# Will this change to a Trainium2 kernel pass its check?

The kernel runs 3 model parts in a row (dino, conformer, roberta) on the 8 cores of one Trainium2 chip. It is written with Tile and Bass and kept as a source tree under src/, which a build step joins into one file. The check builds it, runs it in the instruction-level simulator with the race detector on, and compares the outputs with a reference. The source before the change passes.

## The change

~~~diff
--- a/src/common/exchange.py
+++ b/src/common/exchange.py
@@ -79,8 +79,10 @@
         )
     def _arrival(self, transfer, count):
         self.cc.wait_inc(self.sems[transfer.sem], count, acquire=transfer.acquire)
-    def arrived(self, transfer):
-        self._arrival(transfer, transfer.counts[0])
+    def arrived(self, *transfers):
+        counts = [sum(t.counts[rank] for t in transfers) for rank in range(CORES)]
+        assert len({t.sem for t in transfers}) == 1 and len(set(counts)) == 1, counts
+        self._arrival(transfers[0], counts[0])
     def sent(self, name, srcs, block=False):
         counts = self.leaving.pop(name)
         wait = lambda n: self.cc.wait_inc(self.sems[name], n, acquire_for_writing=srcs, block_collective=block)
--- a/src/conformer/config.py
+++ b/src/conformer/config.py
@@ -14,7 +14,6 @@
 HANDED = ((0, 512), (512, D))
 PLAIN_TURN = ((1, False), (1, True), (2, False), (2, True), (2, False))
 SHARED_TURN = ((1, False), (1, True), (2, True), (2, False), (1, False), (1, True))
-FIRST_TURN = ((2, False), (6, False))
 CONV_TURN = tuple((n, True) for n in (1, 1, 2, 3, 1))
 def input_shard_spec() -> dict[str, tuple]:
     die = ("core_b", "hbm")
--- a/src/conformer/mlp_1.py
+++ b/src/conformer/mlp_1.py
@@ -2,20 +2,15 @@
 from src.common.norm import SQRT
 from src.common.stream import STEADY
 from src.common.turns import of_tile
-from src.conformer.config import FIRST_TURN, D, NT, TAPS
+from src.conformer.config import PLAIN_TURN, D, NT, TAPS
 from src.conformer.mlp import Mlp
-from src.conformer.norm import SummedMoments, counted, keep_warm, turn_of
+from src.conformer.norm import keep_warm, turn_of
 def mlp_1(c, beside):
     nc = c.nc
     with c.areas["mlp"] as c.ph:
-        c.prog.preload(ACTF.Sqrt)
         c.turn_block(0)
-        keep_warm(c, 20)
-        c.m = counted(c, c.xs[0])
-        c.m.invert(SQRT)
         mlp = c.mlp = Mlp(c, "f1", c.f1up, c.f1down, "b_f1up")
-        sums = SummedMoments(c, c.xs[1])
-        c.stream.upto(c.wo.loads[3], behind=sums.last, depth=STEADY)
+        c.stream.upto(c.wo.loads[3], behind=c.m.last, depth=STEADY)
         beside()
         c.diag = c.areas["taps"].tile([P, TAPS * NT, P], BF16, "diag")
         turns = {}
@@ -29,20 +24,17 @@
             for k in range(NT):
                 turns[j].read(k, act and k >= 4)
         own, partner = mlp.up_begin(0), mlp.up_begin(1)
-        turn(0, c.m).in_step(of_tile(c.xs[0]), FIRST_TURN)
+        turn(0, c.m).in_step(of_tile(c.xs[0]), PLAIN_TURN)
         own.by_k(0, 1, 2, 3)
-        normed(1, sums.take())
+        normed(1, c.inputs.finish(1))
         turned(1)
-        second = counted(c, c.xs[2])
-        second.invert(SQRT)
-        normed(2, second)
+        normed(2, c.inputs.finish(2))
         for sums, k in ((partner, 0), (partner, 1), (partner, 2), (own, 4), (partner, 3), (own, 5), (partner, 4)):
             sums.by_k(k)
-        third = counted(c, c.xs[3])
+        third = c.inputs.finish(3)
         turned(2)
         for sums, k in ((own, 6), (partner, 5), (own, 7), (partner, 6), (partner, 7)):
             sums.by_k(k)
-        third.invert(SQRT)
         normed(3, third)
         c.turn_block(2)
         c.prog.preload(ACTF.Silu)
@@ -65,5 +57,5 @@
         save_rest()
         c.stream.upto(c.wo, depth=STEADY)
         c.exchange.sent("p_sent", mlp.parts, block=True)
-    c.areas["x_in"].end()
+    c.x_in.lease.end()
 
--- a/src/conformer/norm.py
+++ b/src/conformer/norm.py
@@ -1,33 +1,19 @@
 from src.common.matmul import add_rows
 from src.common.names import ACTF, ALU, BF16, P
-from src.common.norm import Moments
+from src.common.norm import SQRT, Moments
 from src.common.turns import Turn
 from src.conformer.config import D, EPS
 def moments(c, chunks=2):
     return Moments(c.prog, c.areas["work"], chunks, EPS)
-def counted(c, x):
-    m = moments(c)
-    m.count(*(x[:, i * 512 : (i + 1) * 512] for i in range(2)))
-    m.aggregate()
-    return m
-class SummedMoments(Moments):
-    def __init__(self, c, x):
-        super().__init__(c.prog, c.areas["work"], 2, EPS)
-        nc, self.x = self.nc, x
-        self.sums, minus = self.small("sums", width=2, bufs=1), self.small("minus", width=2, bufs=1)
-        junk = c.ph.tile([P, D], BF16, "junk")
-        for i, (func, scale) in enumerate(((ACTF.Square, D**-0.5), (ACTF.Identity, 1.0 / D))):
-            bias, total = minus[:, i : i + 1], self.sums[:, i : i + 1]
-            nc.scalar.mul(bias, x[:, 0:1], -scale)
-            self.last = nc.scalar.activation(junk[:], x[:], func, bias=bias, scale=scale, accum_out=total)
-    def take(self):
-        nc, square, mean = self.nc, self.sums[:, 0:1], self.sums[:, 1:2]
-        minus_var, self.mean = self.small("minus_var", bufs=1), self.small("mean", bufs=1)
-        nc.vector.scalar_tensor_tensor(minus_var, mean, mean, square, op0=ALU.mult, op1=ALU.subtract)
-        self.root(minus_var, scale=-1.0)
-        nc.vector.tensor_tensor(self.mean, mean, self.x[:, 0:1], op=ALU.add)
-        self.invert_root()
-        return self
+class InputMoments:
+    def __init__(self, c):
+        self.c, self.of = c, [moments(c) for _ in c.xs]
+    def count(self, i, *slots):
+        for j in slots:
+            self.of[j].count(self.c.xs[j][:].rearrange("p (s a b) -> p a s b", s=2, a=2)[:, i])
+    def finish(self, j):
+        self.count(1, j)
+        return self.of[j].finish(SQRT)
 def turn_of(c, name, m, gain, shift, dst_of, func=ACTF.Identity):
     rows = c.areas["rows"].tile([P, D], BF16, f"rows_{name}", tag="rows")
     affine = lambda k: (c.vec(gain, k), c.vec(shift, k))
--- a/src/conformer/plan.py
+++ b/src/conformer/plan.py
@@ -9,7 +9,6 @@
 AREAS = (
     Area("parameters", 9, whole=True),
     Area("keep", 35, whole=True),
-    Area("x_in", 8),
     Area("work", 1, whole=True),
     Area("rows", 4, bufs=2),
     Area("taps", 18),
@@ -25,10 +24,14 @@
     ("b_q", "b_k", "g_a", "b_a", "g_c", "b_c", "b_pw1", "g_dw", "b_dw"),
     ("b_f1up", "g_f2", "b_f2", "b_f2up", "taps"),
 )
+class Input:
+    def __init__(self, prog):
+        self.lease = prog.arena.areas("conformer", Area("x_in", 2 * SLOTS))["x_in"]
+        self.tiles = [self.lease.tile([P, D], BF16, f"x_{j}") for j in range(SLOTS)]
 class Conformer(Layer):
-    def __init__(self, prog, ins, out, x_home):
+    def __init__(self, prog, ins, out, x_in):
         super().__init__(prog, "conformer", AREAS, ins, out)
-        self.x_home = x_home
+        self.x_in, self.xs = x_in, x_in.tiles
         self.diagonals = 0
         self.plan_loads()
     def plan_loads(self):
@@ -50,8 +53,7 @@
         rotary = fill("rotary", rot, *((rot[:, i, :], ins[n][:, :]) for i, n in enumerate(("cos", "sin"))))
         return [*self.vec.loads(area), rotary, self.along.load(area)]
     def place(self):
-        keep, x_in = self.areas["keep"], self.areas["x_in"]
-        self.xs = [x_in.tile([P, D], BF16, f"x_{j}") for j in range(SLOTS)]
+        keep = self.areas["keep"]
         self.h = [keep.tile([P, NT, P], BF16, f"h{j}") for j in range(SLOTS)]
         self.part = {j: keep.tile([P, 2, 512], BF16, f"part{j}") for j in (1, 2, 3)}
         self.q_recv, self.k_recv, self.v_recv, self.mix_recv = (
--- a/src/conformer/traffic.py
+++ b/src/conformer/traffic.py
@@ -1,7 +1,7 @@
 from src.common.exchange import Transfer
 from src.common.home import HOME_SENT
 from src.common.names import CORES, P
-from src.conformer.config import D, HALO_TILES, HANDED, SLOTS
+from src.conformer.config import HALO_TILES, HANDED
 _PARTS = tuple(f"p{j}{half}" for j in (1, 2, 3) for half in range(2))
 QUERY_STEPS = ((0,), (1,), (2,), (3, 4), (5, 6, 7))
 EARLY = (
@@ -18,11 +18,6 @@
 def open_late(c, next_x):
     recv = [t[:] for t in (*c.halo_recv, *c.h[1:], *c.part.values())]
     c.exchange.open([*recv, next_x[:, 1, :], c.home.landed], LATE)
-def load_x(c):
-    low, high, whole = slice(0, D // 2), slice(D // 2, D), slice(0, D)
-    parts = ((0, low), (0, high), *((j, whole) for j in range(1, SLOTS)))
-    rows = lambda core: slice(core * P, (core + 1) * P)
-    c.x_home.read(lambda landed, rank: [(c.xs[j][:, cols], landed[rows(rank ^ j), cols]) for j, cols in parts])
 def slot(j):
     return (j + 1) % CORES
 def share_tokens(c):
--- a/src/dino/down.py
+++ b/src/dino/down.py
@@ -1,6 +1,6 @@
 from src.common.matmul import accumulate, turn_tiles
 from src.common.names import ALU, BF16, F32, P
-from src.dino.config import FT, G, TG, TL
+from src.dino.config import FT, G, KN, TG, TL
 from src.dino.plan import OUT_CHUNKS
 from src.dino.traffic import hand_over, send_home
 AHEAD = 5
@@ -26,7 +26,7 @@
         halves = [(i, 0) for i in range(AHEAD)] + [(i, 1) for i in range(AHEAD)]
         halves += [(i, half) for i in range(AHEAD, len(todo)) for half in (0, 1)]
         def leave(i):
-            c, (m, _) = todo[i]
+            c, (m, part) = todo[i]
             m0, n, _ = OUT_CHUNKS[c]
             if m == m0:
                 turned[c] = turned_ps.tile([TG, G, 512], BF16, "turned")
@@ -34,7 +34,9 @@
             y = ys.pop(i)
             turn_tiles(k.nc, to, lambda g: y[:, g * TG : (g + 1) * TG], k.consts.ident[:], range(G))
             if m == m0 + n - 1:
-                k.nc.scalar.copy(k.rows[c][:], turned[c][:, :, 0 : n * P])
+                run = int(m0 >= KN)
+                rows = k.rows[part, run][:, :, (m0 - KN * run) * P : (m0 + n - KN * run) * P]
+                k.nc.scalar.copy(rows, turned[c][:, :, 0 : n * P])
                 hand_over(k, c)
         for i, half in halves:
             item = todo[i][1]
@@ -48,7 +50,7 @@
                 ready.append(i)
                 beside(i)
         leave(ready.pop(0))
-    send_home(k)
+    send_home(k, 1)
     k.w_down.end()
     k.areas["mlp"].end()
     k.areas["keep"].end()
--- a/src/dino/plan.py
+++ b/src/dino/plan.py
@@ -112,5 +112,6 @@
         self.hid, self.hid_got = (mlp.tile([P, 2, FT, TL], BF16, n) for n in ("hid", "hid_got"))
         self.x2h = mlp.tile([P, 2, KH, TL], F32, "x2h")
         self.down_cols = mlp.tile([P, 2, KH], F32, "down_cols")
-        self.rows = [mlp.tile([TG, G, n * P], BF16, f"rows{c}") for c, (_, n, _) in enumerate(OUT_CHUNKS)]
+        runs = enumerate((KN, KH - KN))
+        self.rows = {(part, i): mlp.tile([TG, G, n * P], BF16, f"rows{part}{i}") for i, n in runs for part in (0, 1)}
 
--- a/src/dino/traffic.py
+++ b/src/dino/traffic.py
@@ -1,17 +1,18 @@
 from src.common.exchange import Transfer
 from src.common.home import HOME_SENT
 from src.common.names import CORES, DIE, P
-from src.dino.config import G, KH, KN, NC, NEXT_T, TG, output_tile
+from src.dino.config import G, KH, KN, NC, NEXT_D, NEXT_T, TG, output_tile
 from src.dino.plan import FPC, NFC, OUT_CHUNKS
 ATTENTION = (*(f"h{c}" for c in range(NC)), "gotA", "gotB")
 MLP = (
-    "ln2_0", "ln2_1", *(f"hid{c}" for c in range(NFC)), "x2", "rows", HOME_SENT,
-    *(f"next{c}" for c, (m0, _, _) in enumerate(OUT_CHUNKS) if m0 < KN),
+    "ln2_0", "ln2_1", *(f"hid{c}" for c in range(NFC)), "x2", "rows0", "rows1", HOME_SENT,
+    *(f"next{m0}" for m0 in sorted({m0 for m0, _, _ in OUT_CHUNKS if m0 < KN})),
 )
 def open_attention(k):
     k.exchange.open([k.h[:], k.gotA[:], k.gotB[:]], ATTENTION)
-def open_mlp(k):
-    k.exchange.open([k.h2all[:], k.hid_got[:], k.x2h[:], k.home.landed], MLP)
+def open_mlp(k, next_x):
+    k.next_x, k.handed = next_x, {}
+    k.exchange.open([k.h2all[:], k.hid_got[:], k.x2h[:], *(t[:] for t in next_x), k.home.landed], MLP)
 def to_pair(k, sem, *copies):
     k.exchange.go(Transfer.across(sem, 1, *copies))
 def exchange_heads(k):
@@ -32,24 +33,43 @@
     to_pair(k, "x2", run(0), run(1))
 def first_run(rank, part):
     return 8 * (rank % 2 ^ part) + G * (rank // 2)
-def place(c, landed, rank):
+def pieces(first):
+    out = []
+    for g in range(G):
+        start = (first + g) * TG
+        at, end = start, min(start + TG, NEXT_T)
+        while at < end:
+            stop = min(end, (at // P + 1) * P)
+            out.append((at // P, at % P, stop - at, g, at - start))
+            at = stop
+    return out
+def hand_over(k, c):
     m0, n, part = OUT_CHUNKS[c]
-    first, col = first_run(rank, part), output_tile(m0, rank % 2)
-    runs = landed.rearrange("(s p) n -> p s n", p=TG)
-    return runs[:, first : first + G, col * P : (col + n) * P]
-def readers(c, rank):
-    m0, _, part = OUT_CHUNKS[c]
-    first, middle = first_run(rank, part), NEXT_T // 2 // TG
-    of_die = (first <= middle + 1, first + G > middle)
-    return [core for core in range(CORES) if m0 < KN and of_die[core // DIE]]
-def hand_over(k, c):
-    if OUT_CHUNKS[c][0] < KN:
-        copies = lambda landed, rank: [(to, place(c, landed, rank), k.rows[c][:]) for to in readers(c, rank)]
-        k.exchange.go(k.home.transfer(f"next{c}", copies))
-def send_home(k):
+    if m0 >= KN:
+        return
+    rows = k.rows[part, 0]
+    def sends(rank):
+        col, out = output_tile(m0, rank % 2) * P, []
+        for tile, row, count, g, at in pieces(first_run(rank, part)):
+            src = rows[at : at + count, g, m0 * P : (m0 + n) * P]
+            for core in range(tile - tile % DIE, tile - tile % DIE + DIE):
+                dst = k.next_x[core ^ tile][row : row + count, col : col + n * P]
+                out.append((core ^ tile, (core, dst, src)))
+        return [copy for _, copy in sorted(out, key=lambda x: x[0])]
+    cols = [slice(lo + m0 * P, lo + (m0 + n) * P) for lo in range(0, NEXT_D, KN * P)]
+    t = Transfer(f"next{m0}", sends, [x[:, c] for x in k.next_x for c in cols], half=True, sent=HOME_SENT)
+    k.exchange.go(t, announce=False)
+    k.handed.setdefault(m0, []).append(t)
+def arrived(k, m0):
+    k.exchange.arrived(*k.handed[m0])
+def send_home(k, i):
+    m, n, _ = output_runs(0)[i]
     def copies(landed, rank):
-        missing = [c for c in range(len(OUT_CHUNKS)) if 0 not in readers(c, rank)]
-        return [(0, place(c, landed, rank), k.rows[c][:]) for c in missing]
-    k.exchange.go(k.home.transfer("rows", copies))
-    k.exchange.sent(HOME_SENT, [t[:] for t in k.rows], block=True)
+        runs = landed.rearrange("(s p) n -> p s n", p=TG)
+        col = output_tile(m, rank % 2) * P
+        first = [first_run(rank, part) for part in range(2)]
+        return [(0, runs[:, at : at + G, col : col + n * P], k.rows[part, i][:]) for part, at in enumerate(first)]
+    k.exchange.go(k.home.transfer(f"rows{i}", copies))
+    if i:
+        k.exchange.sent(HOME_SENT, [t[:] for t in k.rows.values()], block=True)
 
--- a/src/schedule.py
+++ b/src/schedule.py
@@ -1,19 +1,21 @@
 import contextlib
+from src.common.names import ACTF
 from src.common.program import Program
 from src.common.stream import EASY, STEADY
 from src.conformer.attention import attention
 from src.conformer.conv import convolution
 from src.conformer.mlp_1 import mlp_1
 from src.conformer.mlp_2 import mlp_2
-from src.conformer.plan import Conformer
-from src.conformer.traffic import load_x, open_early, open_late
+from src.conformer.norm import InputMoments
+from src.conformer.plan import Conformer, Input
+from src.conformer.traffic import open_early, open_late
 from src.dino.attention import attend
 from src.dino.down import mlp_down
 from src.dino.gate_up import rest_of_hidden
 from src.dino.ln2 import oproj_ln2_gate_up
 from src.dino.plan import Dino
 from src.dino.start import ln1_and_qk
-from src.dino.traffic import open_attention, open_mlp
+from src.dino.traffic import arrived, open_attention, open_mlp, send_home
 from src.roberta.plan import Roberta
 from src.roberta.stages import layers
 from src.roberta.start import prepare
@@ -35,18 +37,30 @@
         ln1_and_qk(k)
         attend(k)
         k.place_mlp()
-        open_mlp(k)
+        x_in = Input(self.prog)
+        open_mlp(k, x_in.tiles)
         oproj_ln2_gate_up(k)
         rest_of_hidden(k)
-        self.conformer = Conformer(self.prog, self.ins[1], self.outs[1], self.dino.home)
+        self.conformer = Conformer(self.prog, self.ins[1], self.outs[1], x_in)
         self.conformer.place()
         self.conformer.make_constants()
         self.stream.upto(self.conformer.f1up, depth=EASY)
         mlp_down(k, self.beside_down)
     def beside_down(self, i):
-        if i == 8:
-            load_x(self.conformer)
+        c = self.conformer
+        if i == 5:
             self.prog.read_sides(self.prog.nc.scalar)
+            self.prog.preload(ACTF.Sqrt)
+        elif i == 7:
+            c.inputs = InputMoments(c)
+            arrived(self.dino, 0)
+            c.inputs.count(0, 0, 1)
+        elif i == 8:
+            c.inputs.count(0, 2, 3)
+        elif i == 10:
+            send_home(self.dino, 0)
+            arrived(self.dino, 2)
+            c.m = c.inputs.finish(0)
     def run_conformer(self):
         c = self.conformer
         self.backlog.add(self.dino.home)
~~~

## Review

The change hands the dino outputs straight into the conformer input tiles of all eight cores instead of through the home buffer. This look at src/dino/plan.py asks for the areas and OUT_CHUNKS.

~~~text
$ cat -n src/dino/plan.py | sed -n '1,80p'
1	import concourse.bass as bass
2	from src.common.arena import Area
3	from src.common.names import BF16, CORES, F32, P
4	from src.common.program import Layer
5	from src.common.stream import Load, Weight, fill, weight
6	from src.common.vectors import ColumnVectors, lone_row, rows_of
7	from src.dino.config import CHUNKS, COL_V, D, E, FH, FT, G, H, HD, KH, KN, KT, NC, NT, T, TG, TL
8	AREAS = (
9	    Area("keep", 13, whole=True),
10	    Area("x_in", 23),
11	    Area("ln1", 14),
12	    Area("attention", 74),
13	    Area("exps", 12),
14	    Area("exact", 22),
15	    Area("mlp", 48),
16	    Area("ln2", 6),
17	    Area("gates", 4, bufs=3),
18	    Area("down", 1, bufs=3),
19	    Area("turned_ps", banks=2),
20	    Area("qk_ps", banks=6, bufs=2),
21	    Area("attention_ps", banks=8),
22	    Area("mlp_ps", banks=8),
23	    Area("down_ps", banks=5, bufs=5),
24	    Area("rows_ps", banks=2, bufs=2),
25	)
26	FC = 512
27	NFC = FH // FC
28	FPC = FC // P
29	DR = 4
30	VW = E + 2
31	OUT_CHUNKS = ((0, 2, 0), (0, 2, 1), (2, 2, 0), (2, 2, 1), (4, 2, 0), (4, 2, 1))
32	WIDE = ("b_o", "ls_a", "g_m", "b_m", "b_down", "ls_m", "b_gate", "b_up")
33	class Dino(Layer):
34	    def __init__(self, prog, ins, out):
35	        super().__init__(prog, "dino", AREAS, ins, out)
36	        self.plan_loads()
37	    def plan_loads(self):
38	        x_in, ins, keep = self.areas["x_in"], self.ins, self.areas["keep"]
39	        packed = lambda name: weight(f"dino_{name}", ins[name], KT, packed=True)
40	        self.raw_q, self.raw_k, self.raw_v = packed("w_q"), packed("w_k"), packed("w_v")
41	        self.xt = [x_in.tile([P, D], BF16, f"xt{c}") for c in range(NC)]
42	        chunk = lambda c, i, n: fill(f"dino_x{c}", self.xt[c], (self.xt[c][0:n], ins["x"][i : i + n, :]))
43	        x = self.x_loads = [chunk(c, i, n) for c, (i, n) in enumerate(CHUNKS)]
44	        row = lambda name: ins[name][:]
45	        self.ln1_row, ln1_row = lone_row("ln1_row", x_in, [row("g_a"), row("b_a")], D)
46	        self.bias_row, bias_row = lone_row("bias_row", x_in, [row("b_q"), row("b_k"), row("b_v")], HD)
47	        self.vec = ColumnVectors(self.nc, "dino", {name: rows_of(ins[name]) for name in WIDE})
48	        self.vec_load = self.vec.load(keep)
49	        self.stream.plan(x[0], ln1_row, self.raw_q, x[1], bias_row, self.raw_k, *x[2:], self.raw_v, self.vec_load)
50	    def plan_late_loads(self):
51	        rank = self.prog.rank
52	        self.w_o = self._w_o()
53	        self.w_down = self._w_down(self.nc.sync.snap(rank % 2))
54	        self.gate, self.up = ([self._gate_up(name, c) for c in range(NFC)] for name in ("w_gate", "w_up"))
55	        rows = self.ins["x"][bass.ds(rank // 2 * TL, TL), :].rearrange("(g p) d -> p g d", g=G)
56	        own_x = fill("own_x", self.own_x, (self.own_x[:], rows))
57	        scale = fill("ls_row", self.ls_row, (self.ls_row[:], self.ins["ls_a"][:].partition_broadcast(P)))
58	        pairs = [w for pair in zip(self.gate, self.up) for w in pair]
59	        self.stream.plan(own_x, scale, *self.w_o, *pairs, self.w_down)
60	    def _gate_up(self, name, c):
61	        return weight(f"dino_{name}{c}", self.ins[name][:, c * FC : (c + 1) * FC], 3)
62	    def _w_o(self):
63	        w = self.ins["w_o"]
64	        third = w[:, :].rearrange("(m two s) n -> two s m n", s=HD, two=2)[:, P:HD]
65	        def thirds(m):
66	            return lambda t: [(t[i * E : (i + 1) * E], third[i, :, m : m + 2, :]) for i in range(2)]
67	        both = lambda r: lambda t: [(t[:, 0], w[r * HD : r * HD + P, :])]
68	        slots = [Load(f"w_oA{r}", [P, 1, D], both(r)) for r in range(CORES)]
69	        pairs = [Load(f"w_oB{m}", [P, 2, D], thirds(m)) for m in (0, 2)]
70	        return [*slots, *pairs]
71	    def _w_down(self, side):
72	        w, loads = self.ins["w_down"], []
73	        near, far = KN * P, (KH - KN) * P
74	        for i in range(2 * FT // DR):
75	            half, row = divmod(i * DR * P, FH)
76	            rows = bass.ds((side if half == 0 else 1 - side) * FH + row, DR * P)
77	            def copies(t, rows=rows):
78	                part = lambda first, n: w[rows, bass.ds(first + side * n, n)].rearrange("(j p) n -> p j n", p=P)
79	                return [(t[:, :, 0:near], part(0, near)), (t[:, :, near : near + far], part(2 * near, far))]
80	            loads.append(Load(f"w_down{i}", [P, DR, KH * P], copies))
~~~

This look at src/dino/down.py asks in which order chunks leave, and where beside(i) runs relative to hand_over.

~~~text
$ cat -n src/dino/down.py | sed -n '1,60p'
1	from src.common.matmul import accumulate, turn_tiles
2	from src.common.names import ALU, BF16, F32, P
3	from src.dino.config import FT, G, TG, TL
4	from src.dino.plan import OUT_CHUNKS
5	from src.dino.traffic import hand_over, send_home
6	AHEAD = 5
7	def down(k, item, acc, half):
8	    m, part = item
9	    w_of = lambda f: k.w_down(half * FT + f, m * P, P)
10	    h_of = lambda f: (k.hid if half == 0 else k.hid_got)[:, part, f, :]
11	    accumulate(k.nc, acc, w_of, h_of, range(FT), first=half == 0, last=half == 1)
12	def finish_tile(k, item, acc, lease):
13	    m, part = item
14	    y = lease.tile([P, TL], BF16, "y")
15	    scale, residual = k.down_cols[:, 0, m : m + 1], k.x2h[:, part, m, :]
16	    k.nc.vector.scalar_tensor_tensor(out=y[:], in0=acc, scalar=scale, in1=residual, op0=ALU.mult, op1=ALU.add)
17	    return y
18	def mlp_down(k, beside):
19	    with (
20	        k.areas["down"] as lease,
21	        k.areas["down_ps"] as ps,
22	        k.areas["rows_ps"] as turned_ps,
23	    ):
24	        todo = [(c, (m, part)) for c, (m0, n, part) in enumerate(OUT_CHUNKS) for m in range(m0, m0 + n)]
25	        accs, ys, turned, ready = {}, {}, {}, []
26	        halves = [(i, 0) for i in range(AHEAD)] + [(i, 1) for i in range(AHEAD)]
27	        halves += [(i, half) for i in range(AHEAD, len(todo)) for half in (0, 1)]
28	        def leave(i):
29	            c, (m, _) = todo[i]
30	            m0, n, _ = OUT_CHUNKS[c]
31	            if m == m0:
32	                turned[c] = turned_ps.tile([TG, G, 512], BF16, "turned")
33	            to = lambda g: turned[c][:, g, (m - m0) * P : (m - m0 + 1) * P]
34	            y = ys.pop(i)
35	            turn_tiles(k.nc, to, lambda g: y[:, g * TG : (g + 1) * TG], k.consts.ident[:], range(G))
36	            if m == m0 + n - 1:
37	                k.nc.scalar.copy(k.rows[c][:], turned[c][:, :, 0 : n * P])
38	                hand_over(k, c)
39	        for i, half in halves:
40	            item = todo[i][1]
41	            if half == 0:
42	                accs[i] = ps.tile([P, 512], F32, "down")[:, 0:TL]
43	            down(k, item, accs[i], half)
44	            if ready:
45	                leave(ready.pop(0))
46	            if half == 1:
47	                ys[i] = finish_tile(k, item, accs.pop(i), lease)
48	                ready.append(i)
49	                beside(i)
50	        leave(ready.pop(0))
51	    send_home(k)
52	    k.w_down.end()
53	    k.areas["mlp"].end()
54	    k.areas["keep"].end()
~~~

This look at src/schedule.py asks for the order of places and opens around the dino and conformer stages.

~~~text
$ cat -n src/schedule.py | sed -n '1,80p'
1	import contextlib
2	from src.common.program import Program
3	from src.common.stream import EASY, STEADY
4	from src.conformer.attention import attention
5	from src.conformer.conv import convolution
6	from src.conformer.mlp_1 import mlp_1
7	from src.conformer.mlp_2 import mlp_2
8	from src.conformer.plan import Conformer
9	from src.conformer.traffic import load_x, open_early, open_late
10	from src.dino.attention import attend
11	from src.dino.down import mlp_down
12	from src.dino.gate_up import rest_of_hidden
13	from src.dino.ln2 import oproj_ln2_gate_up
14	from src.dino.plan import Dino
15	from src.dino.start import ln1_and_qk
16	from src.dino.traffic import open_attention, open_mlp
17	from src.roberta.plan import Roberta
18	from src.roberta.stages import layers
19	from src.roberta.start import prepare
20	def run(tc, ins, outs):
21	    with contextlib.ExitStack() as stack:
22	        schedule = Schedule(Program(tc, stack), ins, outs)
23	        with tc.manual_schedule():
24	            schedule.run_dino()
25	            schedule.run_conformer()
26	            schedule.run_roberta()
27	class Schedule:
28	    def __init__(self, prog, ins, outs):
29	        self.prog, self.ins, self.outs = prog, ins, outs
30	        self.stream, self.backlog = prog.stream, prog.backlog
31	    def run_dino(self):
32	        k = self.dino = Dino(self.prog, self.ins[0], self.outs[0])
33	        k.place_attention()
34	        open_attention(k)
35	        ln1_and_qk(k)
36	        attend(k)
37	        k.place_mlp()
38	        open_mlp(k)
39	        oproj_ln2_gate_up(k)
40	        rest_of_hidden(k)
41	        self.conformer = Conformer(self.prog, self.ins[1], self.outs[1], self.dino.home)
42	        self.conformer.place()
43	        self.conformer.make_constants()
44	        self.stream.upto(self.conformer.f1up, depth=EASY)
45	        mlp_down(k, self.beside_down)
46	    def beside_down(self, i):
47	        if i == 8:
48	            load_x(self.conformer)
49	            self.prog.read_sides(self.prog.nc.scalar)
50	    def run_conformer(self):
51	        c = self.conformer
52	        self.backlog.add(self.dino.home)
53	        open_early(c)
54	        mlp_1(c, lambda: self.backlog.run(3))
55	        attention(c, lambda: self.backlog.run(3))
56	        self.roberta = Roberta(self.prog, self.ins[2], self.outs[2])
57	        open_late(c, self.roberta.x_in)
58	        convolution(c)
59	        mlp_2(c, self.roberta.x_in, self.beside_mlp_2)
60	        self.backlog.add(c.home)
61	    def beside_mlp_2(self, what):
62	        if what == "up":
63	            self.stream.upto(self.roberta.w[0, "w_q"], depth=EASY)
64	            prepare(self.roberta)
65	        elif what == "down":
66	            self.stream.upto(self.roberta.w[0, "w_o"], depth=EASY)
67	        elif what == "rows":
68	            self.stream.upto(self.roberta.w[0, "w_up"].loads[4], depth=STEADY)
69	    def run_roberta(self):
70	        layers(self.roberta, self.backlog.rest)
~~~

OUT_CHUNKS gives six chunks of two column blocks. Hazards named: four Moments live in one work area, x_in placed earlier than dino's late areas, the order of sends and arrivals. Does src/common/norm.py hold four live Moments?

~~~text
$ cat -n src/common/norm.py | sed -n '1,80p'
1	from src.common.names import ACTF, ALU, F32, I32, P
2	SQRT, POW, EXP, NEWTON = "sqrt", "pow", "exp", "newton"
3	RSQRT_MAGIC = float(0x5F1FFFF9)
4	RSQRT_C1, RSQRT_K1 = 2.38924456, 0.703952253
5	RSQRT_ALPHA = RSQRT_K1 * RSQRT_K1
6	RSQRT_SIGMA = 4.0 / (RSQRT_K1 * RSQRT_ALPHA) ** 2
7	class Moments:
8	    def __init__(self, prog, lease, chunks, eps, rows=P):
9	        self.nc, self.consts, self.lease, self.eps, self.n = prog.nc, prog.consts, lease, eps, rows
10	        self.stats = lease.tile([P, chunks, 6], F32, "stats", tag=f"stats{chunks}", bufs=2)
11	        self.chunks = 0
12	    def small(self, name, dtype=F32, width=1, bufs=2):
13	        return self.lease.tile([P, width], dtype, name, bufs=bufs)[0 : self.n]
14	    def count(self, *chunks):
15	        for x in chunks:
16	            self.last = self.nc.vector.bn_stats(out=self.stats[0 : self.n, self.chunks, :], in_=x)
17	            self.chunks += 1
18	        return self.last
19	    def aggregate(self):
20	        mv = self.small("mv", width=2, bufs=3)
21	        self.nc.vector.bn_aggr(out=mv, in_=self.stats[0 : self.n, 0 : self.chunks, :].rearrange("p a b -> p (a b)"))
22	        self.mean, self.var = mv[:, 0:1], mv[:, 1:2]
23	    def invert(self, how):
24	        {SQRT: self._by_sqrt, POW: self._by_pow, EXP: self._by_exp, NEWTON: self._by_newton}[how]()
25	    def finish(self, how):
26	        self.aggregate()
27	        self.invert(how)
28	        return self
29	    def root(self, var=None, scale=1.0):
30	        self.ve = self.small("ve", bufs=3)
31	        var = self.var if var is None else var
32	        self.nc.scalar.activation(self.ve, var, ACTF.Sqrt, bias=self.consts.epsilon(self.eps)[0 : self.n], scale=scale)
33	    def invert_root(self):
34	        self.rstd = self.small("rs", bufs=3)
35	        self.nc.vector.reciprocal(self.rstd, self.ve)
36	    def _by_sqrt(self):
37	        self.root()
38	        self.invert_root()
39	    def _by_exp(self):
40	        self.rstd = self.small("rs", bufs=3)
41	        self.nc.scalar.activation(self.rstd, self.var, ACTF.Ln, bias=self.consts.epsilon(self.eps)[0 : self.n])
42	        self.nc.scalar.activation(self.rstd, self.rstd, ACTF.Exp, scale=-0.5)
43	    def _by_pow(self):
44	        ve, self.rstd = self.small("ve", bufs=3), self.small("rs", bufs=3)
45	        self.nc.vector.tensor_scalar(ve, self.var, self.eps, None, ALU.add)
46	        self.nc.gpsimd.tensor_tensor(out=self.rstd, in0=ve, in1=self.consts.minus_half[0 : self.n], op=ALU.pow)
47	    def _by_newton(self):
48	        nc = self.nc
49	        v, t, w, t2 = (self.small(f"rs_{name}") for name in ("v", "t", "w", "t2"))
50	        y, y0 = self.small("rs_y"), self.small("rs_y0", I32)
51	        guess = y0.bitcast(F32)
52	        nc.vector.tensor_scalar(v, self.var, self.eps, RSQRT_SIGMA, ALU.add, ALU.mult)
53	        nc.vector.tensor_scalar(y0, v.bitcast(I32), -0.5, RSQRT_MAGIC, ALU.mult, ALU.add)
54	        nc.vector.scalar_tensor_tensor(out=t, in0=guess, scalar=guess, in1=v, op0=ALU.mult, op1=ALU.mult)
55	        nc.vector.scalar_tensor_tensor(out=w, in0=t, scalar=-RSQRT_C1, in1=guess, op0=ALU.add, op1=ALU.mult)
56	        nc.vector.scalar_tensor_tensor(out=t2, in0=w, scalar=w, in1=v, op0=ALU.mult, op1=ALU.mult)
57	        nc.vector.scalar_tensor_tensor(out=y, in0=t2, scalar=-3.0 / RSQRT_ALPHA, in1=w, op0=ALU.add, op1=ALU.mult)
58	        self.rstd = y
59	    def normalize(self, out, x):
60	        return self.nc.vector.tensor_scalar(out, x, self.mean, self.rstd, ALU.subtract, ALU.mult)
61	    def scale_centred(self, out, x, gain):
62	        return self.nc.vector.scalar_tensor_tensor(out, x, self.mean, gain, op0=ALU.subtract, op1=ALU.mult)
63	    def finish_scaled(self, out, scaled, shift):
64	        return self.nc.vector.scalar_tensor_tensor(out, scaled, self.rstd, shift, op0=ALU.mult, op1=ALU.add)
~~~

Moments takes its stats tile with bufs=2 under one tag in norm.py line 10, while InputMoments in the change makes one Moments per tile of c.xs before the first count; so a third stats tile reuses the slot of the first. This look at src/common/arena.py asks how an Area is placed at an address.

~~~text
$ cat -n src/common/arena.py | sed -n '1,80p'
1	from concourse.tile import free_sbuf_bytes_per_partition
2	from src.common.names import BANK, BANKS, F32, bytes_of
3	GRAIN = 32
4	class Space:
5	    def __init__(self, size):
6	        self.free = [(0, size)]
7	    def take(self, n, high=False):
8	        gaps = reversed(self.free) if high else self.free
9	        gap = next((g for g in gaps if g[1] - g[0] >= n), None)
10	        if gap is None:
11	            return None
12	        first, end = gap
13	        at = end - n if high else first
14	        i = self.free.index(gap)
15	        self.free[i : i + 1] = [g for g in ((first, at), (at + n, end)) if g[0] < g[1]]
16	        return at
17	    def give(self, at, n):
18	        self.free = sorted([*self.free, (at, at + n)])
19	        joined = []
20	        for first, end in self.free:
21	            if joined and joined[-1][1] == first:
22	                joined[-1] = (joined[-1][0], end)
23	            else:
24	                joined.append((first, end))
25	        self.free = joined
26	class Memory:
27	    def __init__(self, pool, size, grain):
28	        self.pool, self.grain, self.space = pool, grain, Space(size)
29	        self.taken = {}
30	        self.tags = 0
31	    def grains(self, n):
32	        return -(-n // self.grain) * self.grain
33	    def take(self, n, who, high=False):
34	        n = self.grains(n)
35	        at = self.space.take(n, high)
36	        if at is None:
37	            raise MemoryError(f"{who} wants {n} bytes; free: {self.space.free}; taken:\n{self.map()}")
38	        self.taken[at] = n, who
39	        return at
40	    def give(self, at):
41	        n, _ = self.taken.pop(at)
42	        self.space.give(at, n)
43	    def map(self):
44	        return "\n".join(f"  {at:6d} {n:6d} {who}" for at, (n, who) in sorted(self.taken.items()))
45	    def place(self, at, shape, dtype, name, bufs=1, tag=None):
46	        self.tags += 1
47	        return self.pool.tile(shape, dtype, name=name, tag=tag or f"{name}.{self.tags}", bufs=bufs, offset=at)
48	class Arena:
49	    def __init__(self, tc, stack):
50	        size = free_sbuf_bytes_per_partition(tc) // GRAIN * GRAIN
51	        self.sbuf = Memory(stack.enter_context(tc.sbuf_pool(name="sbuf", bufs=1)), size, GRAIN)
52	        self.psum = Memory(stack.enter_context(tc.psum_pool(name="psum", bufs=1)), BANK * BANKS, BANK)
53	    def areas(self, layer, *areas):
54	        return {a.name: Lease(self.psum if a.banks else self.sbuf, layer, a) for a in areas}
55	class Area:
56	    def __init__(self, name, kib=0, banks=0, whole=False, bufs=1):
57	        self.name, self.banks, self.whole, self.bufs = name, banks, whole, bufs
58	        self.size = BANK * banks or 1024 * kib
59	class Ring:
60	    def __init__(self, at, size, bufs, tag):
61	        self.at, self.size, self.bufs, self.tag = at, size, bufs, tag
62	class Lease:
63	    def __init__(self, memory, layer, area):
64	        self.memory, self.area, self.name = memory, area, f"{layer} {area.name}"
65	        self.rings, self.used, self.at = {}, 0, None
66	    def tile(self, shape, dtype, name, tag=None, bufs=None):
67	        tag, bufs = tag or name, bufs or self.area.bufs
68	        if tag not in self.rings:
69	            size = self.memory.grains(bytes_of(shape, dtype))
70	            self.memory.tags += 1
71	            self.rings[tag] = Ring(self._take(size * bufs, tag), size, bufs, f"{self.name}.{tag}.{self.memory.tags}")
72	        ring = self.rings[tag]
73	        assert bytes_of(shape, dtype) <= ring.size, f"{name}: larger than the first tile of {ring.tag}"
74	        return self.memory.place(ring.at, shape, dtype, name, ring.bufs, ring.tag)
75	    def _take(self, n, tag):
76	        self.used += n
77	        if self.used > self.area.size:
78	            raise MemoryError(f"{self.name}: {self.used} bytes with {tag}, its plan says {self.area.size}")
79	        if not self.area.whole:
80	            return self.memory.take(n, f"{self.name}.{tag}")
~~~

Arena line 80 takes the bytes of x_in when the tile is made, and norm.py's stats ring holds two. This grep over docs/ asks where the pages describe a tile pool whose slots are all in use, the release of a tile, and the deadlock that follows.

~~~text
$ grep -rnE 'bufs|releas|deadlock' docs
(library or docs, not printed)
~~~

This grep over the whole of src/ asks who else makes Moments or takes tiles of the stats tag.

~~~text
$ grep -rnE 'moments\(|Moments\(|InputMoments|SLOTS|manual_schedule|tag=' src
src/dino/ln2.py:8:SLOTS = CORES + CORES // 2
src/dino/ln2.py:28:                    stop=s == SLOTS - 1,
src/dino/ln2.py:77:    pairs, thirds = range(8), range(8, SLOTS)
src/dino/ln1.py:10:        self.norm = Moments(k.prog, lease, 3, EPS, self.n)
src/schedule.py:23:        with tc.manual_schedule():
src/common/norm.py:10:        self.stats = lease.tile([P, chunks, 6], F32, "stats", tag=f"stats{chunks}", bufs=2)
src/common/arena.py:45:    def place(self, at, shape, dtype, name, bufs=1, tag=None):
src/common/arena.py:47:        return self.pool.tile(shape, dtype, name=name, tag=tag or f"{name}.{self.tags}", bufs=bufs, offset=at)
src/common/arena.py:66:    def tile(self, shape, dtype, name, tag=None, bufs=None):
src/roberta/norm.py:11:        self.moments = Moments(k.prog, k.areas["small"], 3, EPS)
src/roberta/norm.py:41:        out = k.fin[self.X] = k.areas["residuals"].tile([P, D], BF16, "fin", tag="res")
src/roberta/plan.py:60:        self.bo_row = self.areas["z"].tile([P, D], BF16, "bo_row", tag="z")
src/conformer/norm.py:6:def moments(c, chunks=2):
src/conformer/norm.py:7:    return Moments(c.prog, c.areas["work"], chunks, EPS)
src/conformer/norm.py:9:    m = moments(c)
src/conformer/norm.py:13:class SummedMoments(Moments):
src/conformer/norm.py:32:    rows = c.areas["rows"].tile([P, D], BF16, f"rows_{name}", tag="rows")
src/conformer/norm.py:41:        self.accs, self.moments = [], moments(c, len(groups))
src/conformer/traffic.py:4:from src.conformer.config import D, HALO_TILES, HANDED, SLOTS
src/conformer/traffic.py:23:    parts = ((0, low), (0, high), *((j, whole) for j in range(1, SLOTS)))
src/conformer/config.py:6:SLOTS = 4
src/conformer/mlp_1.py:17:        sums = SummedMoments(c, c.xs[1])
src/conformer/mlp.py:4:from src.conformer.config import NT, QT, SLOTS
src/conformer/mlp.py:11:        self.hid = [c.ph.tile([P, QT, P], BF16, f"{name}_hid{j}") for j in range(SLOTS)]
src/conformer/mlp.py:66:        self.moments = moments(self.c, len(COLS))
src/conformer/project.py:11:        first, before, raw = into or (heads, 0, c.ph.tile([P, 4, P], BF16, f"{self.tag}raw{heads}", tag="raw", bufs=5))
src/conformer/project.py:20:        a, b = (c.ph.tile([P, 4, P], BF16, f"{self.tag}{t}{heads}", tag=f"rot{t}", bufs=2)[:, 0:n, :] for t in "ab")
src/conformer/plan.py:8:from src.conformer.config import D, EPS, HALO, HALO_TILES, NT, Q_SCALE, SLOTS, TAPS
src/conformer/plan.py:54:        self.xs = [x_in.tile([P, D], BF16, f"x_{j}") for j in range(SLOTS)]
src/conformer/plan.py:55:        self.h = [keep.tile([P, NT, P], BF16, f"h{j}") for j in range(SLOTS)]
src/conformer/plan.py:66:        return self.areas["singles"].tile([P, 512 if dtype == F32 else 1024], dtype, name, tag="single")
src/conformer/plan.py:68:        return self.areas["doubles"].tile([P, 1024], F32, name, tag="double")
src/conformer/conv.py:19:    th = c.ph.tile([P, 2, P], F32, f"th{q}", tag="th", bufs=2)
src/conformer/conv.py:82:        m = moments(c, 3)
~~~

SLOTS is 4 in src/conformer/config.py line 6 and norm.py line 10 gives the tag two buffers, so InputMoments makes four live stats tiles on two slots. The docs grep pointed to docs/trainium-docs/programming-models/02-tile.md lines 33 to 246. This look asks when a slot is freed for its next tile.

~~~text
$ cat -n docs/trainium-docs/programming-models/02-tile.md | sed -n '10,68p'
(library or docs, not printed)
~~~

This look at docs/trainium-docs/programming-models/02-tile.md (printed from line 215) asks what waits for the releases under a manual schedule.

~~~text
$ cat -n docs/trainium-docs/programming-models/02-tile.md | sed -n '215,290p'
(library or docs, not printed)
~~~

The page says that tiles of one tag share its slots and, for SBUF and PSUM tiles placed by offset= (as arena.py line 47 places them), that the first write comes after the last use of the tiles written earlier on those bytes. This look at src/dino/ln1.py asks when a passing user of the two-slot stats ring creates its Moments and when it reads them, for comparison with four created at one point.

~~~text
$ cat -n src/dino/ln1.py | sed -n '1,50p'
1	from src.common.names import BF16, P
2	from src.common.norm import EXP, Moments
3	from src.common.turns import Turn
4	from src.dino.config import CHUNKS, D, EPS, KT
5	from src.dino.traffic import to_pair
6	HALF = KT // 2
7	class Chunk:
8	    def __init__(self, k, c, lease, banks):
9	        self.k, self.c, self.n = k, c, CHUNKS[c][1]
10	        self.norm = Moments(k.prog, lease, 3, EPS, self.n)
11	        rows = lease.tile([P, D], BF16, "rows", bufs=2)
12	        bank_of = lambda n: banks.tile([P, 8 * P], BF16, f"turned{len(self.banks)}")
13	        self.turns = Turn(k.prog, rows, self.norm, bank_of, features=lambda j: slice(j, D, KT))
14	    def count(self, pieces=range(3)):
15	        x = self.k.xt[self.c]
16	        for i in pieces:
17	            self.norm.count(x[0 : self.n, i * 512 : (i + 1) * 512])
18	        if 2 in pieces:
19	            self.norm.aggregate()
20	    def scale(self):
21	        self.norm.invert(EXP)
22	    def normalize(self):
23	        return self.turns.normalize(slice(0, D), self.k.xt[self.c][0 : self.n])
24	    def turn(self):
25	        self.banks = []
26	        for half in range(2):
27	            self.banks.append(self.turns.turn(range(half * HALF, (half + 1) * HALF)))
28	    def store(self, half, on_act):
29	        to = self.k.h_own[self.c][:, half * HALF : (half + 1) * HALF]
30	        self.k.chunk_stored = self.turns.read_bank(self.banks[half], to, on_act)
31	    def send(self):
32	        k, c = self.k, self.c
33	        to_pair(k, f"h{c}", (k.h_peer[c][:], k.h_own[c][:]))
34	def turn_params(k, bank, rows):
35	    rows, one = rows[:].rearrange("o i (p j) -> o i j p", j=KT), k.consts.ones[0:1, 0:1]
36	    for i in range(2):
37	        for j in range(KT):
38	            at = i * KT + j
39	            out, src = bank[:, at : at + 1], rows[:, i, j, :]
40	            k.nc.tensor.matmul(out, src, one, start=at == 0, stop=True, skip_group_check=True)
41	def store_params(k, bank):
42	    k.nc.vector.tensor_copy(k.ga[:], bank[:, 0:KT])
43	    k.nc.vector.tensor_copy(k.ba[:], bank[:, KT : 2 * KT])
~~~

This look at src/conformer/mlp_1.py asks where the old code finishes each Moments, which decides when the changed calls of finish for the second to fourth tiles come.

~~~text
$ cat -n src/conformer/mlp_1.py | sed -n '1,70p'
1	from src.common.names import ACTF, ALU, BF16, P
2	from src.common.norm import SQRT
3	from src.common.stream import STEADY
4	from src.common.turns import of_tile
5	from src.conformer.config import FIRST_TURN, D, NT, TAPS
6	from src.conformer.mlp import Mlp
7	from src.conformer.norm import SummedMoments, counted, keep_warm, turn_of
8	def mlp_1(c, beside):
9	    nc = c.nc
10	    with c.areas["mlp"] as c.ph:
11	        c.prog.preload(ACTF.Sqrt)
12	        c.turn_block(0)
13	        keep_warm(c, 20)
14	        c.m = counted(c, c.xs[0])
15	        c.m.invert(SQRT)
16	        mlp = c.mlp = Mlp(c, "f1", c.f1up, c.f1down, "b_f1up")
17	        sums = SummedMoments(c, c.xs[1])
18	        c.stream.upto(c.wo.loads[3], behind=sums.last, depth=STEADY)
19	        beside()
20	        c.diag = c.areas["taps"].tile([P, TAPS * NT, P], BF16, "diag")
21	        turns = {}
22	        turn = lambda j, m: turn_of(c, f"x{j}", m, "g_f1", "b_f1", lambda k: c.h[j][:, k, :])
23	        def normed(j, m):
24	            turns[j] = turn(j, m)
25	            turns[j].normalize(slice(0, D), c.xs[j][:])
26	        def turned(j, act=True):
27	            for k in (0, 4):
28	                turns[j].turn(range(k, k + 4))
29	            for k in range(NT):
30	                turns[j].read(k, act and k >= 4)
31	        own, partner = mlp.up_begin(0), mlp.up_begin(1)
32	        turn(0, c.m).in_step(of_tile(c.xs[0]), FIRST_TURN)
33	        own.by_k(0, 1, 2, 3)
34	        normed(1, sums.take())
35	        turned(1)
36	        second = counted(c, c.xs[2])
37	        second.invert(SQRT)
38	        normed(2, second)
39	        for sums, k in ((partner, 0), (partner, 1), (partner, 2), (own, 4), (partner, 3), (own, 5), (partner, 4)):
40	            sums.by_k(k)
41	        third = counted(c, c.xs[3])
42	        turned(2)
43	        for sums, k in ((own, 6), (partner, 5), (own, 7), (partner, 6), (partner, 7)):
44	            sums.by_k(k)
45	        third.invert(SQRT)
46	        normed(3, third)
47	        c.turn_block(2)
48	        c.prog.preload(ACTF.Silu)
49	        mlp.silu(0, own)
50	        mlp.silu(1, partner)
51	        c.double_rotary()
52	        mlp.up_slot(2, lambda: turned(3, act=False))
53	        c.turn_vectors()
54	        c.along.make_half_selectors(c.areas["parameters"])
55	        nc.vector.tensor_scalar(mlp.hid[0][:], mlp.hid[0][:], 0.5, None, ALU.mult)
56	        mlp.up_slots_alone((3,))
57	        c.f1up.end()
58	        c.more_taps(30)
59	        mlp.down_others("p_sent", lambda: c.more_taps(21))
60	        c.prog.preload(ACTF.Sqrt)
61	        save_rest = mlp.down_own_whole("b_f1down", c.xs[0])
62	        c.f1down.end()
63	        keep_warm(c, 8)
64	        c.m = mlp.moments.finish(SQRT)
65	        save_rest()
66	        c.stream.upto(c.wo, depth=STEADY)
67	        c.exchange.sent("p_sent", mlp.parts, block=True)
68	    c.areas["x_in"].end()
~~~

Old mlp_1.py lines 14, 36 and 41 each make one Moments right before it is counted, and line 17 makes a SummedMoments for tile 1; ln1.py line 10 makes one per Chunk. This look at src/dino/start.py asks whether the passing code ever creates more than two Chunk objects before the first is finished.

~~~text
$ cat -n src/dino/start.py | sed -n '10,82p'
10	V_FIRST = 3
11	def ln1_and_qk(k):
12	    k.nc.scalar.preload_act_table_set("natural_log_exp_and_others")
13	    with (
14	        k.areas["ln1"] as lease,
15	        k.areas["turned_ps"] as turn_ps,
16	        k.areas["qk_ps"] as qk_ps,
17	    ):
18	        sq = {n: lease.tile([P, T], BF16, f"sq_{n}") for n in ("q01", "k01", "qk2")}
19	        stage = Start(k, lease, turn_ps, qk_ps, sq)
20	        stage.begin()
21	        stage.chunks_and_projections()
22	        stage.judge()
23	    k.areas["x_in"].end()
24	class Start:
25	    def __init__(self, k, lease, turn_ps, qk_ps, sq):
26	        self.k, self.lease, self.turn_ps, self.qk_ps, self.sq = k, lease, turn_ps, qk_ps, sq
27	    def acc(self, name):
28	        return self.qk_ps.tile([P, 512], F32, name)
29	    def project(self, c, peer, *what):
30	        project(self.k, self.qk_ps, c, peer, *what)
31	    def begin(self):
32	        k, nc = self.k, self.k.nc
33	        k.stream.upto(k.x_loads[2])
34	        k.prog.read_rank()
35	        k.consts.first()
36	        k.consts.epsilon(EPS)
37	        make_guard_constants(k)
38	        k.prog.warm(WARM, self.acc("q01")[:])
39	        params = self.acc("k01")
40	        turn_params(k, params, k.ln1_row)
41	        k.prog.warm(2, self.acc("q01")[:])
42	        self.chunks = [Chunk(k, c, self.lease, self.turn_ps) for c in range(NC)]
43	        first = self.chunks[0]
44	        first.count()
45	        first.scale()
46	        store_params(k, params)
47	        first.normalize()
48	        first.turn()
49	        first.store(0, on_act=True)
50	        scaled = scale_weights(k, COL_Q01, raw(k.raw_q), HD, range(KT), nc.vector)
51	        k.stream.upto(k.x_loads[-1], behind=scaled)
52	        first.store(1, on_act=True)
53	        first.send()
54	    def chunks_and_projections(self):
55	        k, nc, chunks = self.k, self.k.nc, self.chunks
56	        raw_q, raw_k = raw(k.raw_q), raw(k.raw_k)
57	        own_bias = lambda i, a, b: k.bias_row[:, i, a:b]
58	        k.bias_ps = self.acc("qk2")
59	        project_bias(k, BIAS_Q01, 0, raw_q[:, :, 0:P], own_bias(0, 0, P))
60	        q_first = Projection(k, "q01", 0, False, self.qk_ps)
61	        chunks[1].count()
62	        scale_weights(k, COL_K01, raw_k, P, range(0, 5), nc.scalar)
63	        chunks[1].scale()
64	        scale_weights(k, COL_K01, raw_k, P, range(5, KT), nc.scalar)
65	        project_bias(k, BIAS_K01, 0, raw_k[:, :, 0:P], own_bias(1, 0, P))
66	        project_bias(k, BIAS_QK2, 0, raw_q[:, :, P:HD], own_bias(0, P, HD))
67	        project_bias(k, BIAS_QK2, E, raw_k[:, :, P:HD], own_bias(1, P, HD))
68	        chunks[1].normalize()
69	        chunks[1].turn()
70	        chunks[2].count(range(0, 2))
71	        chunks[1].store(0, on_act=True)
72	        chunks[1].store(1, on_act=False)
73	        chunks[1].send()
74	        chunks[2].count(range(2, 3))
75	        chunks[2].scale()
76	        finish_bias(k, BIAS_Q01, BIAS_QK2 + 1)
77	        keys2 = k.w_qkv[:, :, COL_QK2 + E : COL_K01]
78	        nc.vector.tensor_tensor(out=keys2, in0=raw_k[:, :, P:HD], in1=spread_inner(k.ga[:], E), op=ALU.mult)
79	        q_first.store()
80	        self.project(0, False, "k01")
81	        self.project(1, False, "q01", "k01")
82	        self.step(2)
~~~

start.py line 42 makes all Chunks at once and still passes, but there chunk 2 is counted at line 70 after chunk 0 is done. In the change the third stats tile is written at beside(8) while the first is still used at beside(10). Memory size was not shown. Does the run stop on the stats ring?

## Verdict

1. The change sends dino output directly into the conformer's x tiles and counts four Moments in halves through InputMoments.
2. Before, mlp_1.py lines 14, 36 and 41 each made, counted and aggregated one Moments in turn (tile 1 had a SummedMoments, line 17), so the stats ring of norm.py line 10 (bufs=2) was reused after earlier reads.
3. Now, with SLOTS 4, four stats tiles share two slots. beside(7) writes tiles 0 and 1; beside(8) writes 2 and 3; tile 0 is counted again and aggregated at beside(10), tile 1 in mlp_1. Under the manual schedule (schedule.py line 23) bn_stats into tile 2 needs the release of tile 0, whose last readers stand behind it on Vector: a cycle. start.py lines 42 to 75 also make several early, but the first write of chunk 2 follows the use of chunk 0, so it passes.
4. Arrival order: down.py leaves chunks 0 to 3 before beside(8), chunks 0 and 1 before beside(7), so each send precedes its wait; closed for order.
5. Open: room for 8 KiB of x_in during ln2, where SBUF size was not read. An earlier MemoryError is the main alternative.
6. The stats ring weighs most: deadlock.

Forecast: deadlock.

## The check

~~~text
tile_stack_dino_conformer_roberta.py: 47 modules, 3428 lines
E   concourse.bass_interp.DeadlockException: Deadlock detected!
E   Tile w_f1down_0_12608 (needed by I-28581, InstRemoteWaitInc from src/common/stream.py:74) is waiting for a slot of tag 'w_f1down_0.380' of pool 'sbuf' (bufs=1); live tiles on the bytes of that tag's free slots: w_down0_3251.
E   Tile stats_10344 (needed by I-11796, InstBNStats from src/common/norm.py:16) is waiting for a slot of tag 'conformer work.stats2.355' of pool 'sbuf' (bufs=2); all of that tag's slots are held by stats_10342, stats_10343.
E   If the tiles on a line above must be live at the same time, raise bufs= for their tag or give some of them another tag.
E   If tiles on the same bytes must be live at the same time, give one of them other bytes, for example with offset= or a larger ring window.
Core 0 deadlocked waiting for tile slot w_f1down_0_12608 (space=SB, bytes=524288, tag=Some("w_f1down_0.380_sbuf_95")) in I-28581
Core 0 deadlocked waiting for tile slot stats_10344 (space=SB, bytes=8192, tag=Some("conformer work.stats2.355_sbuf_95")) in I-11796
(cores stuck: [0]; every core's waits and its program are in check.log)
1 failed
~~~

## Finding the cause

Stats_10344, needed by a bn_stats at norm.py line 16, waits while stats_10342 and stats_10343 hold both slots; a load of w_f1down waits behind w_down0 as well. This grep in check.log asks which other instructions are blocked and by what.

~~~text
$ grep -rnE 'waiting for|blocked|stats_|w_down0' check.log
2:Core 0, ins I-11797, InstBNStats from src/common/norm.py:16 deadlocked waiting for instruction I-11796, InstBNStats from src/common/norm.py:16 to start in instruction I-11797
3:Core 0, ins I-11835, InstTensorScalarPtr from src/dino/down.py:16 deadlocked waiting for instruction I-11797, InstBNStats from src/common/norm.py:16 to start in instruction I-11835
4:Core 0, ins I-11853, InstMatmult from src/common/matmul.py:39 deadlocked waiting for instruction I-11835, InstTensorScalarPtr from src/dino/down.py:16 to complete in instruction I-11853
5:Core 0, ins I-11854, InstMatmult from src/common/matmul.py:39 deadlocked waiting for instruction I-11835, InstTensorScalarPtr from src/dino/down.py:16 to complete in instruction I-11854
6:Core 0, ins I-11854, InstMatmult from src/common/matmul.py:39 deadlocked waiting for instruction I-11853, InstMatmult from src/common/matmul.py:39 to start in instruction I-11854
7:Core 0, ins I-11855, InstTensorCopy from src/dino/down.py:39 deadlocked waiting for instruction I-11853, InstMatmult from src/common/matmul.py:39 to complete in instruction I-11855
8:Core 0, ins I-11855, InstTensorCopy from src/dino/down.py:39 deadlocked waiting for instruction I-11854, InstMatmult from src/common/matmul.py:39 to complete in instruction I-11855
9:Core 0, ins I-11856, InstMatmult from src/common/matmul.py:4 deadlocked waiting for instruction I-11854, InstMatmult from src/common/matmul.py:39 to start in instruction I-11856
10:Core 0, ins I-11857, InstMatmult from src/common/matmul.py:4 deadlocked waiting for instruction I-11856, InstMatmult from src/common/matmul.py:4 to start in instruction I-11857
11:Core 0, ins I-11858, InstMatmult from src/common/matmul.py:4 deadlocked waiting for instruction I-11857, InstMatmult from src/common/matmul.py:4 to start in instruction I-11858
12:Core 0, ins I-11859, InstMatmult from src/common/matmul.py:4 deadlocked waiting for instruction I-11858, InstMatmult from src/common/matmul.py:4 to start in instruction I-11859
13:Core 0, ins I-11860, InstMatmult from src/common/matmul.py:4 deadlocked waiting for instruction I-11859, InstMatmult from src/common/matmul.py:4 to start in instruction I-11860
14:Core 0, ins I-11861, InstMatmult from src/common/matmul.py:4 deadlocked waiting for instruction I-11860, InstMatmult from src/common/matmul.py:4 to start in instruction I-11861
15:Core 0, ins I-11862, InstMatmult from src/common/matmul.py:4 deadlocked waiting for instruction I-11861, InstMatmult from src/common/matmul.py:4 to start in instruction I-11862
16:Core 0, ins I-11863, InstMatmult from src/common/matmul.py:4 deadlocked waiting for instruction I-11862, InstMatmult from src/common/matmul.py:4 to start in instruction I-11863
17:Core 0, ins I-11864, InstMatmult from src/common/matmul.py:4 deadlocked waiting for instruction I-11863, InstMatmult from src/common/matmul.py:4 to start in instruction I-11864
[cut]
~~~

A wider stats ring must fit the conformer's work area of 1 KiB, so this grep over the whole of src/ asks which lines take tiles from that area or through small, and with how many buffers.

~~~text
$ grep -rnE '"work"|\.small\(|COLS|moments\(|groups' src
src/dino/units.py:73:def pair_groups(k):
src/dino/units.py:74:    groups = []
src/dino/units.py:77:        groups.append(acc_group(k, a // 6, a % 6, n, k.mix[:, i : i + n, h, :], a))
src/dino/units.py:78:    return groups
src/dino/units.py:79:def head2_groups(k):
src/dino/projections.py:21:    COLS = {"q01": COL_Q01, "k01": COL_K01, "qk2": COL_QK2}
src/dino/projections.py:26:        at, h = self.COLS[what], (k.h_peer if peer else k.h_own)[c]
src/dino/guard.py:25:    COLS = {"q01": slice(0, 2), "k01": slice(3, 5), "qk2": slice(2, 6, 3)}
src/dino/guard.py:30:        out = self.per_token[:, :, self.COLS[what]]
src/dino/attention.py:10:from src.dino.units import RING, UB, head2_groups, head2_units, pair_groups, pair_units
src/dino/attention.py:37:    def normalize(self, safe, groups, read_all_first):
src/dino/attention.py:39:        for acc, _, _ in groups:
src/dino/attention.py:49:            for at, (acc, mix, _) in zip(ats, groups):
src/dino/attention.py:53:            for _, mix, exact in groups:
src/dino/attention.py:56:        for at, (acc, mix, exact) in zip(ats, groups):
src/dino/attention.py:101:                pair_normal = sec.normalize(k.safe[:, 3:4], pair_groups(k), True)
src/dino/attention.py:115:        for _ in sec.normalize(k.safe[:, 2:3], head2_groups(k), False):
src/common/norm.py:20:        mv = self.small("mv", width=2, bufs=3)
src/common/norm.py:30:        self.ve = self.small("ve", bufs=3)
src/common/norm.py:34:        self.rstd = self.small("rs", bufs=3)
src/common/norm.py:40:        self.rstd = self.small("rs", bufs=3)
src/common/norm.py:44:        ve, self.rstd = self.small("ve", bufs=3), self.small("rs", bufs=3)
src/common/norm.py:49:        v, t, w, t2 = (self.small(f"rs_{name}") for name in ("v", "t", "w", "t2"))
src/common/norm.py:50:        y, y0 = self.small("rs_y"), self.small("rs_y0", I32)
src/common/order.py:53:def fill_and_empty(layer, name, groups, ahead, read, touched):
src/common/order.py:57:        for fill, empty, finished in groups:
src/common/exchange.py:44:            replica_groups=GROUPS, shared_outs=shared, sems=len(sems), alternate_barrier_sems=True
src/common/softmax.py:16:        self.shift = self.small("low")
src/common/softmax.py:21:        self.total = self.small("tot")
src/common/softmax.py:25:        self.inverse = self.small("inv")
src/roberta/config.py:14:COLS = [(0, 512), (512, 1024), (512, 768), (768, 1024), (0, 640), (640, 1024)]
src/roberta/config.py:18:    return slice(*COLS[ch])
src/roberta/steps.py:33:        kind, half_name, index = re.fullmatch(r"([A-Za-z]+?)([AB])(\d*)", token).groups()
src/roberta/attention.py:23:    def _qk_sums(self, name, X, *groups):
src/roberta/attention.py:25:        for g in groups:
src/roberta/attention.py:27:        dst = [self.ps[name, X, g][:, i, :] for g in groups for i in range(2)]
src/roberta/attention.py:28:        w_of = lambda kk, j: w(kk, P * (2 * groups[0] + j), P)
src/roberta/ffn.py:4:from src.roberta.config import COLS, KD, KF, NL, T, col, half
src/roberta/ffn.py:49:        groups = [group(c, ps[i % nb][:]) for i, c in enumerate(chunks)]
src/roberta/ffn.py:52:        fill_and_empty(k, f"up_{self.layer}_{X}_{chunks[0]}", groups, nb, read, touched)
(72 lines in all)
~~~

This look at the changed src/conformer/norm.py asks for the exact lines of moments and InputMoments.

~~~text
$ cat -n src/conformer/norm.py | sed -n '1,65p'
1	from src.common.matmul import add_rows
2	from src.common.names import ACTF, ALU, BF16, P
3	from src.common.norm import SQRT, Moments
4	from src.common.turns import Turn
5	from src.conformer.config import D, EPS
6	def moments(c, chunks=2):
7	    return Moments(c.prog, c.areas["work"], chunks, EPS)
8	class InputMoments:
9	    def __init__(self, c):
10	        self.c, self.of = c, [moments(c) for _ in c.xs]
11	    def count(self, i, *slots):
12	        for j in slots:
13	            self.of[j].count(self.c.xs[j][:].rearrange("p (s a b) -> p a s b", s=2, a=2)[:, i])
14	    def finish(self, j):
15	        self.count(1, j)
16	        return self.of[j].finish(SQRT)
17	def turn_of(c, name, m, gain, shift, dst_of, func=ACTF.Identity):
18	    rows = c.areas["rows"].tile([P, D], BF16, f"rows_{name}", tag="rows")
19	    affine = lambda k: (c.vec(gain, k), c.vec(shift, k))
20	    return Turn(c.prog, rows, m, lambda n: c.acc(f"turned_{name}", BF16), dst_of, affine, func=func)
21	def split(c):
22	    c.nc.scalar.copy(c.x_hi[:], c.x[:])
23	    return lambda: c.nc.vector.tensor_tensor(c.x_lo[:], c.x[:], c.x_hi[:], op=ALU.subtract)
24	class ResidualSums:
25	    def __init__(self, c, lhs_of, w_of, bias, groups, bank_of):
26	        self.c, self.lhs_of, self.w_of, self.bias, self.groups, self.bank_of = c, lhs_of, w_of, bias, groups, bank_of
27	        self.accs, self.moments = [], moments(c, len(groups))
28	    def begin(self, i):
29	        c, (lo, n) = self.c, self.groups[i]
30	        self.accs.append(self.bank_of(i)[:, 0:n])
31	        c.along.spread(self.bias, self.accs[i], lo, last=False)
32	        for part in (c.x_hi, c.x_lo):
33	            add_rows(c.nc, self.accs[i], c.consts.ident[:], part[:, lo : lo + n])
34	    def mm(self, i, k, last=False):
35	        lo, n = self.groups[i]
36	        return self.c.nc.tensor.matmul(self.accs[i], self.lhs_of(k), self.w_of(k, lo, n), start=False, stop=last)
37	    def count(self, i):
38	        return self.moments.count(self.accs[i])
39	    def save(self, *groups):
40	        cols = [slice(lo, lo + n) for lo, n in self.groups]
41	        return [self.c.nc.scalar.copy(self.c.x[:, cols[i]], self.accs[i]) for i in groups]
42	def keep_warm(c, n):
43	    return c.prog.warm(n, c.acc("warm")[:])
~~~

check.log shows I-11797 behind I-11796 on bn_stats, then down.py line 16 and matmuls behind them. The grep for the work area was cut at 40 of 72 lines, so the room left there was not shown in full. Does a stats2 ring of four tiles clear both waits named in the message?

The message names stats_10344, needed by bn_stats I-11796 (norm.py line 16), waiting for the tag conformer work.stats2, whose two slots stats_10342 and stats_10343 hold. InputMoments (conformer/norm.py line 10), added by the change, makes one Moments per x tile, four with SLOTS 4, while common/norm.py line 10 gives the tag bufs=2. beside_down counts tiles 0 and 1 at step 7, tiles 2 and 3 at step 8, and reads tile 0 again at step 10, tile 1 later in mlp_1. The third tile's bn_stats therefore waits for an aggregate that stands behind it in the order. Later matmuls of down wait on down.py line 16 behind it, so w_down0 is likely never given to w_f1down_0; that line is a consequence.

~~~diff
--- a/src/common/norm.py
+++ b/src/common/norm.py
@@ -7,7 +7,7 @@
 class Moments:
     def __init__(self, prog, lease, chunks, eps, rows=P):
         self.nc, self.consts, self.lease, self.eps, self.n = prog.nc, prog.consts, lease, eps, rows
-        self.stats = lease.tile([P, chunks, 6], F32, "stats", tag=f"stats{chunks}", bufs=2)
+        self.stats = lease.tile([P, chunks, 6], F32, "stats", tag=f"stats{chunks}", bufs=4 if chunks == 2 else 2)
         self.chunks = 0
     def small(self, name, dtype=F32, width=1, bufs=2):
         return self.lease.tile([P, width], dtype, name, bufs=bufs)[0 : self.n]
~~~

The build should no longer stop on the stats2 ring and the w_f1down wait likely goes with it. The ring grows by two 64-byte slots, which likely fits the 1 KiB work area. The outputs likely match; the strided reads of half-landed x tiles remain the main risk.

~~~text
tile_stack_dino_conformer_roberta.py: 47 modules, 3428 lines
Relative error of output 0 in the simulator: 2.993e-03
Relative error of output 1 in the simulator: 4.718e-03
Relative error of output 2 in the simulator: 7.087e-03
1 passed
~~~

## Why

The change fails at the build on the stats2 ring of the conformer's work area. InputMoments makes four Moments, while src/common/norm.py line 10 gave their tag two buffers. In beside_down, step 7 begins counting x tiles 0 and 1 and step 8 tiles 2 and 3, but tile 0 is counted again and aggregated at step 10, tile 1 in mlp_1. The message has stats_10344 waiting while stats_10342 and stats_10343 hold both slots. With bufs=4 for two-chunk stats as the sole further edit the check passed, and the wait of w_f1down_0 went with it. In these runs a third stats2 tile written while the first two still awaited a count and their aggregation failed on two slots and held on four, while the earlier source, whose counted aggregated each Moments it made in the same call, held on two.

Read before the verdict: src/dino/plan.py:1-80, src/dino/down.py:1-60, src/schedule.py:1-80, src/common/norm.py:1-80, src/common/arena.py:1-80, docs/trainium-docs/programming-models/02-tile.md:10-68, docs/trainium-docs/programming-models/02-tile.md:215-290, src/dino/ln1.py:1-50, src/conformer/mlp_1.py:1-70, src/dino/start.py:10-82.
